# Will this change to a Trainium2 kernel pass its check?

The kernel runs 3 model parts in a row (falcon3, mt5d, qwen306) on the 8 cores of one Trainium2 chip. It is written with Tile and Bass and kept as a source tree under src/, which a build step joins into one file. The check builds it, runs it in the instruction-level simulator with the race detector on, and compares the outputs with a reference. The source before the change passes.

## The change

~~~diff
--- a/src/falcon3/load.py
+++ b/src/falcon3/load.py
@@ -40,11 +40,11 @@
         mark = k.w.load(w, *paired(k, w[:, 2 * lo:2 * hi, :], "falcon3_w_" + n, 2 * group + lo, 2 * group + hi))
         if hi == 2:
             p.ffn_in.setdefault(group, []).append(mark)
-def down(k, part, pieces):
+def down(k, part, pieces, which=None):
     p = k.f
     lo, hi = DOWN[part:part + 2]
     src = k.ins["falcon3_w_down"].rearrange("(k p) n -> p k n", p=128)[:, :, 128 * lo:128 * hi]
     n = 8 // pieces
-    for j in range(0, 8, n):
+    for j in range(0, 8, n) if which is None else [n * i for i in which]:
         p.down_in[part] += n * [k.w.load(p.down[part], p.down[part][:, j:j + n, :], src[:, j:j + n, :])]
 
--- a/src/mt5d/ffn.py
+++ b/src/mt5d/ffn.py
@@ -42,13 +42,12 @@
 def own_tokens(k):
     p, at = k.m, ds(k.rank * OWN, OWN)
     k.pool.tensor_copy(p.o_mix[:], p.mix_all[1][:, 0:6, at])
-    return k.G.up(k.pool.tensor_copy(p.o_x[:], p.x[:, :, at]))
-def own(k, banks, after, beside):
+    k.G.up(k.pool.tensor_copy(p.o_x[:], p.x[:, :, at]))
+def own(k, banks, beside):
     p, c = k.m, k.c
     a, col, row = (k.bank[i] for i in banks)
     split = "p (r m) n -> p r m n"
-    k.P.wait(after)
-    k.V.wait(k.P.up(out.product(k, out.side_by_side(a, OWN), p.wco, p.o_mix, range(6), 0, OWN)), after)
+    k.V.wait(k.P.up(out.product(k, out.side_by_side(a, OWN), p.wco, p.o_mix, range(6), 0, OWN)))
     beside(0)
     x_in = k.V.up(k.dve.tensor_tensor(p.o_x[:], a[:, 0:144].rearrange("p (i n) -> p i n", i=6), p.o_x[:], ALU.add))
     k.A.wait(x_in)
@@ -64,7 +63,6 @@
     k.V.wait(ready)
     k.P.wait(k.V.up(k.dve.tensor_scalar(p.diag[:], c.ident_f[0:OWN, 0:OWN], r, None, ALU.mult)))
     k.V.wait(k.P.up(k.pe.matmul(row[:, 0:OWN], c.ones_f[0:OWN, :], p.diag[:], start=True, stop=True)))
-    beside(2)
     k.V.up(k.dve.tensor_tensor(p.o_h[:], p.o_g[:], row[:, 0:OWN].unsqueeze(1).to_broadcast([128, 6, OWN]), ALU.mult))
 def products(k, m):
     p = k.m
--- a/src/mt5d/load.py
+++ b/src/mt5d/load.py
@@ -10,6 +10,15 @@
     dst = getattr(k.m, "w" + name)
     src = k.ins["mt5d_w_" + name][:, ds(k.head * 128, 128)].rearrange("(c p m) n -> m p c n", p=128, m=2)
     k.m.w_in["w" + name] = [k.w.load(dst, dst[:, m::2, :], src[m]) for m in range(2)]
+def attentions(k, beside):
+    head_columns(k, "q")
+    memory(k)
+    for i, name in enumerate(("k", "v", "cq")):
+        head_columns(k, name)
+        beside(i)
+    memory_columns(k, "ck")
+    memory_columns(k, "cv")
+    plain(k, "wo", "w_o")
 def memory(k):
     p = k.m
     p.w_in["mem"] = [k.w.load(p.mem, p.mem[:], k.ins["mt5d_mem"].rearrange("(p t) d -> p t d", t=5))]
@@ -17,11 +26,4 @@
     dst = getattr(k.m, "w" + name)
     src = k.ins["mt5d_w_" + name][:, ds(k.head * 128, 128)].rearrange("(p kt) n -> p kt n", kt=6)
     k.m.w_in["w" + name] = [k.w.load(dst, dst[:], src)]
-def source(k):
-    memory(k)
-    memory_columns(k, "ck")
-    memory_columns(k, "cv")
-def heads(k):
-    for n in ("q", "k", "v", "cq"):
-        head_columns(k, n)
 
--- a/src/schedule.py
+++ b/src/schedule.py
@@ -41,8 +41,8 @@
     for t in range(2):
         with Section(k):
             if t == 0:
-                k.w.hold_sent(p.mix[1])
-                load.gate_up(k, 0, "up", 0, 1)
+                k.w.hold_sent(p.mix[0])
+                load.gate_up(k, 0, "up")
             wo.run(k, t)
         wo.send(k, t)
     with Section(k):
@@ -52,9 +52,8 @@
     wo.send_squares(k)
     wo.send_residual(k)
     with Section(k):
-        k.w.hold_sent(p.x1g[1])
+        k.w.hold_sent(p.x1g[0])
         k.w.depth = 4
-        load.gate_up(k, 0, "up", 1, 2)
         load.gate_up(k, 1)
         ffn.start(k)
         for group in (2, 3):
@@ -64,35 +63,32 @@
         ffn.finish(k, lambda: tables(k, SILU))
         down.first(k)
         down.product(k, (4, 5))
-        m_load.heads(k)
-        m_load.source(k)
-        load.down(k, 1, 4)
+        m_load.attentions(k, lambda i: load.down(k, 1, 4, ((0,), (1,), (2, 3))[i]))
     down.send(k, 0)
 def mt5d(k):
     p = k.m
     with Section(k):
         qkv.gained(k, ("wq", "wk", "wv"), "mt5d_g_a")
-        qkv.gained(k, ("wcq",), "mt5d_g_c")
         down.others(k, 6)
-        memory.turn(k, range(5), (4, 5, 7, 0, 1))
+        memory.turn(k, (0, 1, 2), (4, 5, 7))
     with Section(k):
         tables(k, LN_EXP)
         p.norm.square(p.y0[:], reduce.add_up(k, 0, 2))
-        memory.keys(k, (4, 5))
+        memory.turn(k, (3, 4), (0, 1))
     qkv.send(k, p.y0)
     with Section(k):
         k.w.hold(p.norm.factors(k.bank[3]))
-        m_load.plain(k, "wo", "w_o")
-        q_load.keys(k, 0, 4)
+        q_load.keys(k, 0, 6)
+        qkv.gained(k, ("wcq",), "mt5d_g_c")
+        memory.keys(k, (4, 5))
+    qkv.send_factors(k)
+    with Section(k):
         memory.values(k, 6, 0, 4, k.A, k.act.copy)
         memory.values(k, 7, 4, 5, k.V, k.dve.tensor_copy)
-    qkv.send_factors(k)
-    with Section(k):
-        down.product(k, (6,), by_dve=True)
     with Section(k):
         m_attention.run(k)
         k.w.hold(p.mix_in)
-        q_load.keys(k, 4, 8)
+        q_load.keys(k, 6, 8)
         m_load.plain(k, "wco", "w_co")
         m_load.paired(k, "gate", "w_gate")
         m_load.paired(k, "up", "w_up")
@@ -101,6 +97,7 @@
     m_attention.send(k, 0)
     with Section(k):
         k.turner.run(k, 8, (0, 1, 2, 5))
+        down.product(k, (6,), by_dve=True)
         reduce.copy(k)
         q_attention.zeros(k)
         q_qkv.gains(k)
@@ -115,11 +112,12 @@
         k.turner.run(k, 8, (4, 5, 6))
         down.product(k, (7,))
     with Section(k):
+        m_ffn.own_tokens(k)
         k.w.hold(m_ffn.first(k, lambda: tables(k, GELU)))
         q_load.values(k, 2, 8)
     m_ffn.send_next(k)
     with Section(k):
-        m_ffn.own(k, (4, 5, 6), m_ffn.own_tokens(k), lambda i: down.product(k, (8 + i,), by_dve=i == 0))
+        m_ffn.own(k, (4, 5, 6), lambda i: down.product(k, (8 + i,), by_dve=i == 0))
         tables(k, LN_EXP)
     qkv.send(k, p.o_h)
     down.send(k, 1)
@@ -128,12 +126,11 @@
     with Section(k):
         q_load.rest(k)
         q_qkv.take_x(k, 4)
-        tiles = [(11, down.fill(k, 11))]
+        tiles = [(10, down.fill(k, 10))]
         q_qkv.run(k, 4, 5, 6, 7)
-        units = [m_ffn.products(k, 0)]
+        tiles.append((11, down.fill(k, 11)))
         q_attention.scores(k, 4, 5, 6)
-        units.append(m_ffn.products(k, 1))
-        tiles.append((14, down.fill(k, 14)))
+        units = [m_ffn.products(k, m) for m in range(2)]
         q_attention.turned(k, 4, 5, 6)
         q_attention.mixed(k, 4)
         q_ffn.parts(k, p.wo, p.mix, 2, 7, p.part[0], p.mix_in, p.w_in["wo"])
@@ -145,7 +142,7 @@
         m_ffn.rest(k, units, (4, 5, 6))
         for i, full in tiles:
             down.move(k, i, k.bank[i % 4], full)
-        down.product(k, (12, 13, 15))
+        down.product(k, (12, 13, 14, 15))
         tables(k, LN_EXP)
     m_ffn.send(k)
     down.send(k, 2)
~~~

## Review

The diff changes src/schedule.py in hunks that start at old lines 41 to 145. Which sections, bank numbers and holds does the unchanged schedule set around the first of those hunks?

~~~text
$ cat -n src/schedule.py | sed -n '30,109p'
30	        load.gate_up(k, 0, "gate")
31	        k.c.make_rest(k)
32	        front.run(k)
33	    attention.send(k, 0)
34	    with Section(k):
35	        attention.second(k)
36	    attention.send(k, 1)
37	    with Section(k):
38	        k.c.turn_cols(k, k.bank[6])
39	        front.own_x(k)
40	        warm(k, 4, 11)
41	    for t in range(2):
42	        with Section(k):
43	            if t == 0:
44	                k.w.hold_sent(p.mix[1])
45	                load.gate_up(k, 0, "up", 0, 1)
46	            wo.run(k, t)
47	        wo.send(k, t)
48	    with Section(k):
49	        wo.squares(k)
50	        wo.residual(k)
51	        warm(k, 4, 14)
52	    wo.send_squares(k)
53	    wo.send_residual(k)
54	    with Section(k):
55	        k.w.hold_sent(p.x1g[1])
56	        k.w.depth = 4
57	        load.gate_up(k, 0, "up", 1, 2)
58	        load.gate_up(k, 1)
59	        ffn.start(k)
60	        for group in (2, 3):
61	            load.gate_up(k, group)
62	        load.down(k, 0, 4)
63	        k.w.depth = 6
64	        ffn.finish(k, lambda: tables(k, SILU))
65	        down.first(k)
66	        down.product(k, (4, 5))
67	        m_load.heads(k)
68	        m_load.source(k)
69	        load.down(k, 1, 4)
70	    down.send(k, 0)
71	def mt5d(k):
72	    p = k.m
73	    with Section(k):
74	        qkv.gained(k, ("wq", "wk", "wv"), "mt5d_g_a")
75	        qkv.gained(k, ("wcq",), "mt5d_g_c")
76	        down.others(k, 6)
77	        memory.turn(k, range(5), (4, 5, 7, 0, 1))
78	    with Section(k):
79	        tables(k, LN_EXP)
80	        p.norm.square(p.y0[:], reduce.add_up(k, 0, 2))
81	        memory.keys(k, (4, 5))
82	    qkv.send(k, p.y0)
83	    with Section(k):
84	        k.w.hold(p.norm.factors(k.bank[3]))
85	        m_load.plain(k, "wo", "w_o")
86	        q_load.keys(k, 0, 4)
87	        memory.values(k, 6, 0, 4, k.A, k.act.copy)
88	        memory.values(k, 7, 4, 5, k.V, k.dve.tensor_copy)
89	    qkv.send_factors(k)
90	    with Section(k):
91	        down.product(k, (6,), by_dve=True)
92	    with Section(k):
93	        m_attention.run(k)
94	        k.w.hold(p.mix_in)
95	        q_load.keys(k, 4, 8)
96	        m_load.plain(k, "wco", "w_co")
97	        m_load.paired(k, "gate", "w_gate")
98	        m_load.paired(k, "up", "w_up")
99	        m_load.plain(k, "down", "w_down")
100	        load.down(k, 2, 4)
101	    m_attention.send(k, 0)
102	    with Section(k):
103	        k.turner.run(k, 8, (0, 1, 2, 5))
104	        reduce.copy(k)
105	        q_attention.zeros(k)
106	        q_qkv.gains(k)
107	    with Section(k):
108	        cross.run(k)
109	        k.w.hold(p.mix_in)
~~~

The schedule shows down.product tile 6 moved out of its own section, q_load.keys widened to 0..6 before the hold on p.mix_in, and the wo load moved into attentions. Following down.product and down.fill in the diff: which banks and parts do tiles 6, 10, 11, 12 and 14 use in src/falcon3/down.py?

~~~text
$ cat -n src/falcon3/down.py | sed -n '1,70p'
1	from src.common.tokens import pairs
2	from src.falcon3.config import DOWN, MT5, SPLIT
3	def move(k, i, b, full, by_dve=False):
4	    p = k.f
5	    line, copy = (k.V, k.dve.tensor_copy) if i % 2 or by_dve else (k.A, k.act.copy)
6	    part, first = p.part[(i >= MT5) + (i >= SPLIT)], (24 * i if i < MT5 else 32 * (i - MT5) if i < SPLIT else 32 * (i - SPLIT))
7	    line.wait(full)
8	    for at, n in ((0, 24), (24, 8)) if i >= MT5 else ((0, 24),):
9	        src = b[:, 8 * at:8 * at + 8 * n].rearrange("p (s n) -> p s n", s=8)
10	        last = copy(part[:, :, first + at:first + at + n], src)
11	    p.bank_free[i % 4] = line.up(last)
12	def matmul(k, i, j):
13	    p, n = k.f, 256 if i >= MT5 else 192
14	    part = next(g for g in range(3) if i < DOWN[g + 1])
15	    k.P.wait(p.hid_in[j], p.down_in[part][j])
16	    return k.pe.matmul(k.bank[i % 4][:, 0:n], p.down[part][:, j, pairs(i - DOWN[part])], p.hid[:, j, 0:n], start=j == 0, stop=j == 7)
17	def others(k, bank):
18	    p, b = k.f, k.bank[bank]
19	    for i in range(MT5):
20	        for j in range(8):
21	            mm = k.pe.matmul(b[:, 64 * i:64 * i + 64], p.down[0][:, j, pairs(i)], p.hid[:, j, 192:256], start=i == 0 and j == 0, stop=j == 7,
22	                             skip_group_check=True)
23	    k.A.wait(k.P.up(mm))
24	    out = p.part[1][:, :, 128:176].rearrange("p s (i n) -> p s i n", i=MT5)
25	    k.A.up(k.act.copy(out, b[:, 0:384].rearrange("p (i s n) -> p s i n", i=MT5, s=8)))
26	def first(k):
27	    p = k.f
28	    k.P.wait(*(p.bank_free[i] for i in range(4)))
29	    for j in range(8):
30	        for i in range(4):
31	            mm = matmul(k, i, j)
32	            if j == 7:
33	                move(k, i, k.bank[i], k.P.up(mm))
34	def fill(k, i):
35	    k.P.wait(k.f.bank_free[i % 4])
36	    for j in range(8):
37	        mm = matmul(k, i, j)
38	    return k.P.up(mm)
39	def product(k, tiles, by_dve=False):
40	    for i in tiles:
41	        move(k, i, k.bank[i % 4], fill(k, i), by_dve)
42	def send(k, i):
43	    k.x.scatter(k.f.part_in[i][:], k.f.part[i][:], "R p S f -> S p R f")
~~~

Tile i uses bank i mod 4, and move writes p.part[0], p.part[1] or p.part[2], chosen by MT5 and SPLIT. The diff drops beside(2), which was tile 10, from own before down.send(k, 1), and moves tile 10 after it. Which values do SPLIT, DOWN and MT5 have, and where are they used?

~~~text
$ grep -rnE 'SPLIT|MT5\b|DOWN\b|part_in|f\.part\b' src
src/schedule.py:189:    into = (*f.mix_all, *f.x1_all, f.ssq_all, f.x1_own, *f.part_in, m.h_all, m.r_all, *m.mix_all, m.part_in, m.next_in, q.sum1, q.sum2)
src/qwen306/plan.py:40:        self.part = [E.take(f"q_part{i}", [128, 128], BF16, live) for i in range(2)]
src/common/stages.py:1:F_FRONT, F_ATT, F_WO, F_WO2, F_FFN, F_FFN2, F_DOWN, F_DOWN2 = range(8)
src/mt5d/reduce.py:7:    k.V.wait(added(k, b[:, 0:144], lambda s: p.part_in[:, s, :]))
src/mt5d/plan.py:2:from src.common.stages import F_DOWN, F_DOWN2, F_FFN, F_FFN2, F_FRONT, F_WO2, M_CO, M_CROSS, M_FFN, M_MID, M_OUT, M_QKV, M_SELF, Q_ATT, Q_FFN, Q_OUT, Q_QKV
src/mt5d/plan.py:8:        self.memT = A.take("m_memT", [128, 6, 640], BF16, (F_DOWN, M_QKV))
src/mt5d/plan.py:27:        self.part_in = B.take("m_part_in", [128, 8, 144], BF16, (M_FFN, Q_OUT))
src/mt5d/plan.py:29:        self.part = B.take("m_part", [128, 8, 6, 24], BF16, (M_SELF, Q_OUT))
src/mt5d/ffn.py:98:    k.x.scatter(k.m.part_in[:], k.m.part[:].rearrange("p s i n -> p s (i n)"), "R p S f -> S p R f")
src/falcon3/down.py:2:from src.falcon3.config import DOWN, MT5, SPLIT
src/falcon3/down.py:6:    part, first = p.part[(i >= MT5) + (i >= SPLIT)], (24 * i if i < MT5 else 32 * (i - MT5) if i < SPLIT else 32 * (i - SPLIT))
src/falcon3/down.py:8:    for at, n in ((0, 24), (24, 8)) if i >= MT5 else ((0, 24),):
src/falcon3/down.py:13:    p, n = k.f, 256 if i >= MT5 else 192
src/falcon3/down.py:14:    part = next(g for g in range(3) if i < DOWN[g + 1])
src/falcon3/down.py:16:    return k.pe.matmul(k.bank[i % 4][:, 0:n], p.down[part][:, j, pairs(i - DOWN[part])], p.hid[:, j, 0:n], start=j == 0, stop=j == 7)
src/falcon3/down.py:19:    for i in range(MT5):
src/falcon3/down.py:24:    out = p.part[1][:, :, 128:176].rearrange("p s (i n) -> p s i n", i=MT5)
src/falcon3/down.py:25:    k.A.up(k.act.copy(out, b[:, 0:384].rearrange("p (i s n) -> p s i n", i=MT5, s=8)))
src/falcon3/down.py:43:    k.x.scatter(k.f.part_in[i][:], k.f.part[i][:], "R p S f -> S p R f")
src/falcon3/reduce.py:3:from src.falcon3.config import MT5, OUT, SPLIT
src/falcon3/reduce.py:8:        k.V.wait(added(k, b[:, 0:144], lambda s: p.part_in[0][:, s, :], x1[:, 0:MT5, 0:24]))
src/falcon3/reduce.py:11:        k.V.wait(added(k, b[:, 0:192], lambda s: p.part_in[2][:, s, :], x1[:, SPLIT:OUT, :]))
src/falcon3/reduce.py:12:        return k.V.up(k.dve.tensor_copy(p.y0T[:, SPLIT:OUT, :], b[:, 0:192].rearrange("p (i n) -> p i n", n=32)))
src/falcon3/reduce.py:13:    added(k, b[:, 0:128], lambda s: p.part_in[1][:, s, 0:128], x1[:, MT5:SPLIT, :])
src/falcon3/reduce.py:14:    k.V.wait(added(k, b[:, 128:176], lambda s: p.part_in[1][:, s, 128:176], x1[:, 0:MT5, 24:32], first=False))
src/falcon3/reduce.py:15:    k.dve.tensor_copy(p.y0T[:, MT5:SPLIT, :], b[:, 0:128].rearrange("p (i n) -> p i n", n=32))
src/falcon3/reduce.py:16:    return k.V.up(k.dve.tensor_copy(p.y0T[:, 0:MT5, 24:32], b[:, 128:176].rearrange("p (i n) -> p i n", n=8)))
src/falcon3/reduce.py:18:    k.G.up(k.pool.tensor_copy(k.f.y0T[:, 0:MT5, 0:24], k.m.y0[:]))
src/falcon3/reduce.py:22:    for (lo, hi), bank, (line, copy) in zip((((0, 4), (4, SPLIT)), ((SPLIT, 12), (12, OUT)))[i], banks, ((k.A, k.act.copy), (k.V, k.dve.tensor_copy))):
src/falcon3/reduce.py:23:        b, n, at = k.bank[bank].bitcast(BF16), hi - lo, lo - SPLIT * i
src/falcon3/reduce.py:34:    got, first, n = by_token(k.y0_all[i][:, :]), 128 * SPLIT * i, (128 * SPLIT, 128 * (OUT - SPLIT))[i]
src/falcon3/config.py:5:MT5 = 6
src/falcon3/config.py:6:DOWN = (0, 6, 12, 16)
src/falcon3/config.py:7:SPLIT = 10
src/falcon3/plan.py:2:from src.falcon3.config import DOWN, OUT, PARTS, SPLIT
src/falcon3/plan.py:3:from src.common.stages import F_ATT, F_DOWN, F_FFN, F_FFN2, F_FRONT, F_WO, F_WO2, M_CO, M_FFN, M_MID, M_OUT, M_QKV, M_SELF, Q_FFN, Q_OUT
src/falcon3/plan.py:17:        self.down = [C.take(f"f_down{i}", [128, 8, 128 * (DOWN[i + 1] - DOWN[i])], BF16, (F_FFN, M_CO)) for i in range(3)]
src/falcon3/plan.py:25:        self.part_in = [r.take(f"f_part_in{i}", [128, 8, n], BF16, live) for i, (r, n, live) in enumerate(zip(
src/falcon3/plan.py:26:            (E0, A, A), PARTS, ((F_DOWN, M_QKV), (M_CO, Q_OUT), (M_CO, Q_OUT))))]
src/falcon3/plan.py:27:        self.part = [E1.take(f"f_part{i}", [128, 8, n], BF16, (F_DOWN, last)) for i, (n, last) in enumerate(zip(PARTS, (M_SELF, Q_FFN, Q_FFN)))]
(44 lines in all)
~~~

SPLIT is 10, so part 1 holds tiles 6 to 9 (4 x 32 = 128 columns, then 48), and tile 10 belongs to part 2, sent last; losing beside(2) does not starve send 1. Where are hold, hold_sent, depth and load of k.w, and Section, which the diff relies on, defined?

~~~text
$ grep -rnE 'def (hold|hold_sent|load|wait|up)\b|\bdepth\b|class |def keys|def gained|def turn\b|def own_tokens|def turned|def values' src
src/schedule.py:17:        k.w.depth = 6
src/schedule.py:56:        k.w.depth = 4
src/schedule.py:63:        k.w.depth = 6
src/qwen306/plan.py:3:class Plan:
src/qwen306/attention.py:28:def turned(k, A, B, C):
src/qwen306/ffn.py:4:def parts(k, w, src, depth, bank, out, after, loaded):
src/qwen306/ffn.py:7:    k.A.wait(columns(k, b, w, src, 8, depth, 16))
src/qwen306/cache.py:2:class Turner:
src/qwen306/load.py:14:def keys(k, lo, hi):
src/qwen306/load.py:19:def values(k, lo, hi):
src/common/products.py:4:def columns(k, bank, w, src, tiles, depth, tokens, how=pairs, at=0):
src/common/products.py:6:        for j in range(depth):
src/common/products.py:8:                             start=at == 0 and i == 0 and j == 0, stop=j == depth - 1, skip_group_check=True)
src/common/arena.py:11:class Arena:
src/common/arena.py:35:class Region:
src/common/lines.py:1:class Counter:
src/common/lines.py:5:    def up(self, ins, by=1, line=None):
src/common/lines.py:13:class Line(Counter):
src/common/lines.py:17:    def up(self, ins):
src/common/lines.py:23:    def wait(self, *marks):
src/common/lines.py:32:class Engine:
src/common/lines.py:44:class Section:
src/common/stream.py:3:class Stream:
src/common/stream.py:7:        self.depth, self.marks, self.held = 4, [], []
src/common/stream.py:8:    def load(self, tensor, dst, src):
src/common/stream.py:11:        if len(self.marks) >= self.depth:
src/common/stream.py:12:            self.line.wait(self.marks[-self.depth])
src/common/stream.py:19:    def hold(self, *marks):
src/common/stream.py:21:    def hold_sent(self, tensor):
src/common/stream.py:25:class Batch:
src/common/stream.py:28:    def load(self, tensor, dst, src):
src/common/consts.py:14:class Consts:
src/common/consts.py:41:    def load(self, k):
src/common/exchange.py:10:class Exchange:
src/common/norms.py:20:class Columns:
src/common/kernel.py:10:class Kernel:
src/mt5d/plan.py:3:class Plan:
src/mt5d/memory.py:2:def turn(k, tiles, banks):
src/mt5d/memory.py:12:def keys(k, banks):
src/mt5d/memory.py:21:def values(k, bank, lo, hi, line, copy):
(48 lines in all)
~~~

That grep gave src/common/stream.py:3-28 for load, hold and hold_sent. The diff changes hold_sent to p.mix[0] and p.x1g[0], and moves the wo load ahead of the hold on p.norm.factors. What do hold and hold_sent wait for, and does load itself protect a reused destination?

~~~text
$ cat -n src/common/stream.py | sed -n '1,40p'
1	from src.common.lines import Counter
2	DEPTH = 6
3	class Stream:
4	    def __init__(self, k):
5	        self.k, self.line = k, k.S
6	        self.slots = [Counter(k, f"w{i}") for i in range(DEPTH)]
7	        self.depth, self.marks, self.held = 4, [], []
8	    def load(self, tensor, dst, src):
9	        slot = self.slots[len(self.marks) % DEPTH]
10	        self.line.wait((slot, slot.n))
11	        if len(self.marks) >= self.depth:
12	            self.line.wait(self.marks[-self.depth])
13	        mark = slot.up(self.line.eng.dma_start(out=dst, in_=src), 16, self.line)
14	        self.marks.append(mark)
15	        for touched in ((tensor.name, True), *self.held):
16	            self.k.section.touch(mark, *touched)
17	        self.held = []
18	        return mark
19	    def hold(self, *marks):
20	        self.line.wait(*marks)
21	    def hold_sent(self, tensor):
22	        sp = self.line.eng
23	        sp.clobber_nop([sp.lower_ap(tensor[:])])
24	        self.held.append((tensor.name, True))
25	class Batch:
26	    def __init__(self, k, name, line):
27	        self.k, self.count, self.tensors, self.line = k, Counter(k, name), set(), line
28	    def load(self, tensor, dst, src):
29	        self.count.up(self.line.eng.dma_start(out=dst, in_=src), 16, self.line)
30	        self.tensors.add(tensor.name)
31	    def close(self):
32	        mark = (self.count, self.count.n)
33	        for name in self.tensors:
34	            self.k.section.touch(mark, name, True)
35	        return mark
~~~

Needed too are the lifetimes of the destinations named in the diff (wo, wq, wcq, mem, wck, o_x, o_h). In which region and from which stage to which stage does src/mt5d/plan.py, named by the SPLIT grep, place each one?

~~~text
$ cat -n src/mt5d/plan.py | sed -n '1,55p'
1	from src.common.arena import BF16, F32
2	from src.common.stages import F_DOWN, F_DOWN2, F_FFN, F_FFN2, F_FRONT, F_WO2, M_CO, M_CROSS, M_FFN, M_MID, M_OUT, M_QKV, M_SELF, Q_ATT, Q_FFN, Q_OUT, Q_QKV
3	class Plan:
4	    def __init__(self, a):
5	        self.w_in = {}
6	        A = a.region("A", 24, 15)
7	        self.mem = A.take("m_mem", [128, 5, 768], BF16, (F_FFN, M_QKV))
8	        self.memT = A.take("m_memT", [128, 6, 640], BF16, (F_DOWN, M_QKV))
9	        A = a.region("A", 0, 24)
10	        self.wo = A.take("m_wo", [128, 6, 768], BF16, (F_FFN, M_CROSS))
11	        self.wco = A.take("m_wco", [128, 6, 768], BF16, (M_QKV, M_FFN))
12	        self.x = A.take("m_x", [128, 6, 192], F32, (M_MID, M_FFN))
13	        self.sq = a.region("A", 45.75).take("m_sq", [128, 6, 192], BF16, (M_MID, M_FFN))
14	        self.h = a.region("E", 8).take("m_h", [128, 6, 192], BF16, (M_MID, M_CROSS))
15	        D = a.region("D")
16	        for n in ("wck", "wcv", "wq", "wk", "wv", "wcq"):
17	            setattr(self, n, D.take("m_" + n, [128, 6, 128], BF16, (F_FRONT, M_CROSS)))
18	        self.ck = D.take("m_ck", [128, 640], BF16, (F_FRONT, M_CROSS))
19	        self.cv = D.take("m_cv", [128, 5, 128], BF16, (F_FRONT, M_CROSS))
20	        B = a.region("B0")
21	        self.gate = B.take("m_gate", [128, 6, 256], BF16, (F_FFN2, Q_FFN))
22	        self.up = B.take("m_up", [128, 6, 256], BF16, (F_FFN2, Q_FFN))
23	        self.down = B.take("m_down", [128, 2, 768], BF16, (F_FFN2, Q_FFN))
24	        self.h_all = B.take("m_h_all", [128, 8, 144], BF16, (M_QKV, Q_FFN))
25	        self.r_all = B.take("m_r_all", [128, 8, 24], F32, (M_QKV, M_FFN))
26	        self.mix_all = [t.take(f"m_mix_all{i}", [128, 8, 192], BF16, (M_SELF, M_FFN)) for i, t in enumerate((B, D))]
27	        self.part_in = B.take("m_part_in", [128, 8, 144], BF16, (M_FFN, Q_OUT))
28	        self.next_in = B.take("m_next_in", [128, 8, 96], BF16, (M_FFN, Q_QKV))
29	        self.part = B.take("m_part", [128, 8, 6, 24], BF16, (M_SELF, Q_OUT))
30	        self.next = B.take("m_next", [128, 6, 16], BF16, (M_FFN, Q_ATT))
31	        self.hid = B.take("m_hid", [128, 2, 192], BF16, (M_FFN, Q_FFN))
32	        self.l_x = B.take("m_l_x", [128, 6, 16], F32, (M_FFN, M_FFN))
33	        self.l_sq, self.l_h = (B.take("m_l_" + n, [128, 6, 16], BF16, (M_FFN, M_FFN)) for n in ("sq", "h"))
34	        self.l_r, self.l_g = (B.take("m_l_" + n, [128, w], F32, (M_FFN, M_FFN)) for n, w in (("r", 16), ("g", 64)))
35	        self.l_act = B.take("m_l_act", [128, 32], F32, (M_FFN, M_FFN))
36	        self.l_hid = B.take("m_l_hid", [128, 2, 16], BF16, (M_FFN, M_FFN))
37	        self.act = [B.take(f"m_act{i}", [128, 192], F32, (M_FFN, Q_FFN)) for i in range(2)]
38	        self.o_mix = B.take("m_o_mix", [128, 6, 24], BF16, (M_FFN, M_FFN))
39	        self.o_x, self.o_g = (B.take("m_o_" + n, [128, 6, 24], F32, (M_CROSS, Q_OUT)) for n in "xg")
40	        self.o_sq, self.o_h = (B.take("m_o_" + n, [128, 6, 24], BF16, (M_FFN, Q_FFN)) for n in ("sq", "h"))
41	        self.diag = B.take("m_diag", [24, 24], F32, (M_FFN, Q_FFN))
42	        S = a.region("S", 4, 4)
43	        live = (F_DOWN2, Q_FFN)
44	        self.y0 = S.take("m_y0", [128, 6, 24], BF16, live)
45	        self.ysq = S.take("m_ysq", [128, 6, 24], BF16, live)
46	        self.r = S.take("m_r", [128, 24], F32, live)
47	        self.small = S.take("m_small", [128, 24], F32, live)
48	        self.qk = S.take("m_qk", [128, 2, 192], BF16, live)
49	        self.mix = S.take("m_mix", [128, 192], BF16, live)
50	        self.inv = S.take("m_inv", [128, 192], F32, live)
51	        self.memT_in, self.cv_in = [], []
52	        S = a.region("S", 13, 8)
53	        self.vT = S.take("m_vT", [128, 192], BF16, (M_QKV, M_SELF))
54	        self.v = S.take("m_v", [128, 2, 128], BF16, (M_QKV, M_SELF))
55	        self.p = [S.take(f"m_p{g}", [128, n], BF16, (M_SELF, M_SELF)) for g, n in enumerate((128, 128, 192))]
~~~

hold waits for given marks on the load line, hold_sent clobbers one tensor, and load itself waits for its slot and depth. m_wo is at A 0 from F_FFN, m_mem at A 24. Which falcon3 tiles lie in region A, and until which stage, in src/falcon3/plan.py?

~~~text
$ cat -n src/falcon3/plan.py | sed -n '1,60p'
1	from src.common.arena import BF16, F32
2	from src.falcon3.config import DOWN, OUT, PARTS, SPLIT
3	from src.common.stages import F_ATT, F_DOWN, F_FFN, F_FFN2, F_FRONT, F_WO, F_WO2, M_CO, M_FFN, M_MID, M_OUT, M_QKV, M_SELF, Q_FFN, Q_OUT
4	EARLY = (F_FRONT, F_FRONT)
5	class Plan:
6	    def __init__(self, a):
7	        self.ffn_in = {}
8	        A = a.region("A")
9	        self.x_rows = A.take("f_x_rows", [128, 2, 2048], BF16, EARLY)
10	        self.xT = A.take("f_xT", [128, 16, 256], BF16, EARLY)
11	        self.wq, self.wk, self.wv = (A.take(f"f_w{n}", [128, 16, 256], BF16, EARLY) for n in "qkv")
12	        self.wo = A.take("f_wo", [128, 16, 256], BF16, (F_FRONT, F_WO2))
13	        B = a.region("B0"), a.region("B1")
14	        self.gate, self.up = ([r.take(f"f_{n}{g}", [128, 4, 1024], BF16, (F_FRONT, F_FFN)) for g in range(4)] for r, n in zip(B, ("gate", "up")))
15	        C = a.region("C")
16	        self.down_in = [[], [], []]
17	        self.down = [C.take(f"f_down{i}", [128, 8, 128 * (DOWN[i + 1] - DOWN[i])], BF16, (F_FFN, M_CO)) for i in range(3)]
18	        self.x_gained = a.region("C").take("f_x_gained", [128, 2, 256], F32, (F_FRONT, F_WO2))
19	        E = a.region("E")
20	        self.mix_all = [E.take(f"f_mix_all{t}", [128, 8, 256], BF16, (F_ATT, F_WO2)) for t in range(2)]
21	        self.x1_all = [E.take(f"f_x1_all{t}", [128, 8, 256], BF16, (F_WO, F_FFN2)) for t in range(2)]
22	        self.x1_own = E.take("f_x1_own", [128, 8, 64], BF16, (F_WO2, Q_FFN))
23	        self.ssq_all = E.take("f_ssq_all", [8, 256], F32, (F_WO, F_FFN))
24	        E0, E1, A = a.region("E"), a.region("E", 8), a.region("A", 40)
25	        self.part_in = [r.take(f"f_part_in{i}", [128, 8, n], BF16, live) for i, (r, n, live) in enumerate(zip(
26	            (E0, A, A), PARTS, ((F_DOWN, M_QKV), (M_CO, Q_OUT), (M_CO, Q_OUT))))]
27	        self.part = [E1.take(f"f_part{i}", [128, 8, n], BF16, (F_DOWN, last)) for i, (n, last) in enumerate(zip(PARTS, (M_SELF, Q_FFN, Q_FFN)))]
28	        self.junk = a.region("E", 8).take("f_junk", [128, 2048], BF16, EARLY)
29	        S = a.region("S", 0, 8)
30	        self.q, self.k, self.v = (S.take(f"f_{n}", [128, 2, 256], BF16, (F_FRONT, F_ATT)) for n in "qkv")
31	        self.mix = [S.take(f"f_mix{t}", [128, 256], BF16, (F_ATT, F_WO2)) for t in range(2)]
32	        self.x_ownT = S.take("f_x_ownT", [128, 2, 256], BF16, (F_FRONT, F_WO2))
33	        self.rbc = S.take("f_rbc", [128, 256], F32, (F_FRONT, F_FFN2))
34	        self.small = S.take("f_small", [128, 16], F32, (F_FRONT, F_FFN))
35	        F = a.region("S", 8, 9)
36	        self.t1, self.t2 = (F.take(f"f_t{i}", [128, 2, 256], F32, EARLY) for i in (1, 2))
37	        self.tables = F.take("f_tables", [128, 2, 256], F32, EARLY)
38	        self.cos_rows, self.sin_rows = (F.take(f"f_{n}_rows", [128, 2, 128], BF16, EARLY) for n in ("cos", "sin"))
39	        self.diag = F.take("f_diag", [128, 2, 128], F32, EARLY)
40	        self.gain, self.gain_raw = F.take("f_gain", [128, 16], F32, EARLY), F.take("f_gain_raw", [128, 16], BF16, EARLY)
41	        W = a.region("S", 8, 8)
42	        self.x1f = [W.take(f"f_x1f{t}", [128, 2, 128], F32, (F_WO, F_FFN)) for t in range(2)]
43	        self.x1g = [W.take(f"f_x1g{t}", [128, 256], BF16, (F_WO, F_FFN)) for t in range(2)]
44	        self.sq = [W.take(f"f_sq{t}", [128, 256], BF16, (F_WO, F_WO2)) for t in range(2)]
45	        self.x1b = W.take("f_x1b", [128, 8, 64], BF16, (F_WO, F_FFN))
46	        self.ssq = W.take("f_ssq", [1, 256], F32, (F_WO, F_FFN))
47	        self.diag2 = W.take("f_diag2", [128, 2, 128], F32, (F_WO, F_FFN))
48	        T = a.region("S", 17, 4)
49	        self.p = [T.take(f"f_p{t}", [128, 256], BF16, (F_ATT, F_ATT)) for t in range(2)]
50	        self.pT = [T.take(f"f_pT{t}", [128, 2, 128], BF16, (F_ATT, F_ATT)) for t in range(2)]
51	        self.plain = a.region("S", 20).take("f_plain", [128, 2, 256], BF16, EARLY)
52	        self.x_own = a.region("S", 19).take("f_x_own", [128, 2, 256], BF16, (F_FRONT, F_ATT))
53	        self.hid = a.region("S", 0).take("f_hid", [128, 8, 256], BF16, (F_FFN, M_CO))
54	        self.act = [a.region("S", 4 + 3 * t).take(f"f_act{t}", [128, 256], F32, (F_FFN, F_FFN2)) for t in range(2)]
55	        self.glu = [a.region("S", 16 + 2 * t).take(f"f_glu{t}", [128, 2, 256], F32, (F_FFN, F_FFN2)) for t in range(2)]
56	        Y = a.region("S", 8, 5)
57	        self.y0T = Y.take("f_y0T", [128, 16, 32], BF16, (F_DOWN, Q_OUT))
58	        self.y0r = [Y.take(f"f_y0r{i}", [32, 128 * n], BF16, (M_OUT, Q_OUT)) for i, n in enumerate((SPLIT, OUT - SPLIT))]
~~~

m_wo and m_mem are placed by stage; q_load.keys now asks for the range 0 to 6 before the hold on p.mix_in, instead of 0 to 4. The class grep named Turner in src/qwen306/cache.py. What orders the reuse of its banks?

~~~text
$ cat -n src/qwen306/cache.py | sed -n '1,50p'
1	from src.common.arena import BF16
2	class Turner:
3	    def __init__(self, k):
4	        self.next = 0
5	    def run(self, k, count, banks):
6	        p, free = k.q, {}
7	        for i in range(count):
8	            b, bank = self.next, banks[i % len(banks)]
9	            self.next += 1
10	            ps = k.bank[bank].bitcast(BF16)
11	            k.P.wait(free.get(bank), p.w_in["k_rows"][b // 2])
12	            for t in range(4):
13	                full = k.pe.transpose(ps[:, 128 * t:128 * t + 128], p.k_rows[b // 2][:, b % 2, t, :], k.c.ident[:])
14	            line, copy = (k.A, k.act.copy) if b % 5 in (1, 3) else (k.V, k.dve.tensor_copy)
15	            line.wait(k.P.up(full))
16	            free[bank] = line.up(copy(p.kT[:, b, :], ps[:, 0:512]))
17	        return list(free.values())
~~~

The class grep found keys and values in src/qwen306/load.py, at lines 14 and 19; Turner reads k_rows. Which destination does each key load write, and does it wait for the turner?

~~~text
$ cat -n src/qwen306/load.py | sed -n '1,50p'
1	def paired(k, name, source):
2	    dst = getattr(k.q, name)
3	    src = k.ins["qwen306_" + source].rearrange("(c p m) n -> p c (m n)", p=128, m=2)
4	    k.q.w_in[name] = [k.w.load(dst, dst[:].rearrange("p (c m) n -> p c (m n)", m=2), src)]
5	def plain(k, name, source):
6	    dst = getattr(k.q, name)
7	    k.q.w_in[name] = [k.w.load(dst, dst[:], k.ins["qwen306_" + source].rearrange("(k p) n -> p k n", p=128))]
8	def past(k, name, source, lo, hi):
9	    src = k.ins[source].rearrange("b o (p t) d -> p (b o) (t d)", p=128)
10	    for h in range(lo, hi):
11	        dst = getattr(k.q, name)[h]
12	        mark = k.w.load(dst, dst[:].rearrange("p b t d -> p b (t d)"), src[:, 2 * h:2 * h + 2, :])
13	        k.q.w_in.setdefault(name, []).append(mark)
14	def keys(k, lo, hi):
15	    past(k, "k_rows", "qwen306_k_past", lo, hi)
16	def front(k, names):
17	    for n in names:
18	        paired(k, "w" + n, "w_" + n)
19	def values(k, lo, hi):
20	    past(k, "v_past", "qwen306_v_past", lo, hi)
21	def rest(k):
22	    plain(k, "wo", "w_o")
23	    paired(k, "gate", "w_gate")
24	    paired(k, "up", "w_up")
~~~

Each key load waits for nothing of the turner, k_rows[h] is its own destination; f_part_in1 and 2 are taken in turn from region A, from 40 on. m_mem and m_memT occupy A 24 to 39 (2 x 7.5 KiB) until M_QKV. Where does src/qwen306/plan.py, seen in the SPLIT grep, place k_rows, and from which stage?

~~~text
$ cat -n src/qwen306/plan.py | sed -n '1,60p'
1	from src.common.arena import BF16, F32
2	from src.common.stages import F_FFN2, M_CO, M_FFN, M_OUT, M_SELF, Q_ATT, Q_FFN, Q_OUT, Q_QKV
3	class Plan:
4	    def __init__(self, a):
5	        self.w_in = {}
6	        B = a.region("B1")
7	        self.v_past, self.k_rows = ([B.take(f"q_{n}{h}", [128, 2, 4, 128], BF16, (F_FFN2 + 1, last)) for h in range(8)]
8	                                    for n, last in (("v_past", Q_ATT), ("k_rows", Q_QKV)))
9	        self.kT = a.region("A", 24).take("q_kT", [128, 16, 512], BF16, (M_SELF, Q_ATT))
10	        C = a.region("C")
11	        self.gate, self.up = (C.take("q_" + n, [128, 8, 384], BF16, (M_FFN, Q_FFN)) for n in ("gate", "up"))
12	        self.sum1 = a.region("X").take("q_sum1", [128, 8, 128], BF16, (M_CO, Q_OUT))
13	        self.sum2 = a.region("B0", 29.5).take("q_sum2", [128, 8, 128], BF16, (M_CO, Q_OUT))
14	        A = a.region("A")
15	        self.wq = A.take("q_wq", [128, 8, 256], BF16, (M_CO, Q_OUT))
16	        self.wk = A.take("q_wk", [128, 8, 128], BF16, (M_CO, Q_OUT))
17	        self.wv = A.take("q_wv", [128, 8, 128], BF16, (M_CO, Q_OUT))
18	        self.wo = A.take("q_wo", [128, 2, 1024], BF16, (M_OUT, Q_OUT))
19	        self.down = A.take("q_down", [128, 3, 1024], BF16, (M_OUT, Q_OUT))
20	        E = a.region("E", 0, 8)
21	        live = (M_CO, Q_OUT)
22	        self.qpad = E.take("q_qpad", [128, 16, 32], BF16, live)
23	        self.qrow = E.take("q_qrow", [128, 4, 32], BF16, live)
24	        self.x = E.take("q_x", [128, 8, 16], F32, live)
25	        self.x0 = E.take("q_x0", [128, 8, 16], BF16, live)
26	        self.h = E.take("q_h", [128, 8, 16], BF16, live)
27	        self.sq = E.take("q_sq", [128, 8, 16], BF16, live)
28	        self.r = E.take("q_r", [128, 16], F32, live)
29	        self.col = E.take("q_col", [16, 1], F32, live)
30	        self.u, self.usq, self.ur, self.t, self.gain, self.gain_cos = (
31	            E.take("q_" + n, [128, 48], F32, live) for n in ("u", "usq", "ur", "t", "gain", "gain_cos"))
32	        self.inv = E.take("q_inv", [128, 32], F32, live)
33	        self.k = E.take("q_k", [128, 16], BF16, live)
34	        self.v = E.take("q_v", [16, 128], BF16, live)
35	        self.s2 = E.take("q_s2", [128, 16], F32, live)
36	        self.small = E.take("q_small", [128, 8], F32, live)
37	        self.p = E.take("q_p", [128, 528], BF16, live)
38	        self.pT = E.take("q_pT", [128, 5, 32], BF16, live)
39	        self.mix = E.take("q_mix", [128, 2, 16], BF16, live)
40	        self.part = [E.take(f"q_part{i}", [128, 128], BF16, live) for i in range(2)]
41	        self.g = E.take("q_g", [128, 2, 48], F32, live)
42	        self.act = E.take("q_act", [128, 48], F32, live)
43	        self.hid = E.take("q_hid", [128, 3, 16], BF16, live)
44	        S = a.region("S", 13, 5)
45	        self.y2T = S.take("q_y2T", [128, 8, 16], BF16, (Q_FFN, Q_OUT))
46	        self.y2r = S.take("q_y2r", [16, 1024], BF16, (Q_FFN, Q_OUT))
~~~

k_rows is in B1, 16 to 32 KiB, clear of mem. A new hazard: in the section of schedule line 102, turner.run uses banks (0, 1, 2, 5), and the moved tile 6 uses bank 2 (6 mod 4) waiting for bank_free[2], p.hid_in and p.down_in. Do up, wait or Section in src/common/lines.py order accesses inside one section by themselves?

~~~text
$ cat -n src/common/lines.py | sed -n '1,80p'
1	class Counter:
2	    def __init__(self, k, name):
3	        self.k, self.sem, self.n, self.base, self.clocks = k, k.tc.alloc_semaphore(name), 0, 0, {}
4	        k.counters.append(self)
5	    def up(self, ins, by=1, line=None):
6	        ins.then_inc(self.sem, by)
7	        self.n += by
8	        self.clocks[self.n] = dict(line.seen)
9	        return self, self.n
10	def implies(mark, other):
11	    (who, n), (c, m) = mark, other
12	    return n >= m if who is c else who.clocks[n].get(c, 0) >= m
13	class Line(Counter):
14	    def __init__(self, k, eng, name):
15	        super().__init__(k, name)
16	        self.eng, self.seen, self.name, self.open = eng, {}, name, set()
17	    def up(self, ins):
18	        mark = super().up(ins, 1, self)
19	        for touched in self.open:
20	            self.k.section.touch(mark, *touched)
21	        self.open = set()
22	        return mark
23	    def wait(self, *marks):
24	        for m in marks:
25	            if m is None:
26	                continue
27	            who, n = m
28	            if n > who.base and n > self.seen.get(who, 0):
29	                self.eng.wait_ge(who.sem, n - who.base)
30	                for c, v in (*who.clocks[n].items(), (who, n)):
31	                    self.seen[c] = max(v, self.seen.get(c, 0))
32	class Engine:
33	    def __init__(self, line):
34	        self.line = line
35	    def __getattr__(self, name):
36	        method, line = getattr(self.line.eng, name), self.line
37	        def call(*args, **kw):
38	            named = (("out" if i == 0 else "", a) for i, a in enumerate(args))
39	            for key, a in (*named, *kw.items()):
40	                if hasattr(a, "tensor"):
41	                    line.open.add((a.tensor.name, key in ("out", "accum_out")))
42	            return method(*args, **kw)
43	        return call
44	class Section:
45	    def __init__(self, k):
46	        self.k, self.done, self.last = k, {}, {}
47	    def __enter__(self):
48	        for c in self.k.counters:
49	            c.base = c.n
50	        self.body = self.k.tc.tile_critical(done=self.done)
51	        self.body.__enter__()
52	        self.k.section = self
53	        return self
54	    def touch(self, mark, name, writes):
55	        who, n = mark
56	        self.last.setdefault((name, writes), {})[who] = n
57	    def marks(self, name):
58	        found = dict(self.last.get((name, True), {}))
59	        if not (found and name in self.k.arena.constants):
60	            for who, n in self.last.get((name, False), {}).items():
61	                found[who] = max(n, found.get(who, 0))
62	        found = list(found.items())
63	        return [m for m in found if not any(implies(o, m) for o in found if o is not m)]
64	    def __exit__(self, *exc):
65	        if exc[0] is None:
66	            for c in self.k.counters:
67	                if c.n > c.base:
68	                    self.done[c.sem, c.n - c.base] = []
69	                assert not getattr(c, "open", None), f"{c.name}: no mark behind the uses of {c.open}"
70	            for name in dict.fromkeys(name for name, _ in self.last):
71	                for who, n in self.marks(name):
72	                    self.done.setdefault((who.sem, n - who.base), []).append(self.k.arena.tensors[name][:])
73	        self.k.section = None
74	        return self.body.__exit__(*exc)
~~~

Section gives order only between sections, so inside line 102's section bank 2 has no such wait: the turner copy of b=6 (ACT, 6 mod 5 = 1) is unwaited. The diff also puts own_tokens (Pool, reads p.x) beside m_ffn.first. Does src/mt5d/ffn.py's first write p.x or the tiles that own_tokens touches?

~~~text
$ cat -n src/mt5d/ffn.py | sed -n '1,70p'
1	from src.common import norms
2	from src.common.kernel import ACT, ALU, ds
3	from src.common.tokens import pairs
4	from src.mt5d import out, qkv
5	from src.mt5d.config import DIM, OWN
6	def gain(k, n):
7	    return k.c.col("mt5d_g_m").unsqueeze(3).to_broadcast([128, 3, 2, n])
8	def first(k, behind):
9	    p, c = k.m, k.c
10	    b, u, o = k.bank[1], k.bank[2], k.bank[7]
11	    split = "p (r m) n -> p r m n"
12	    k.P.wait(*p.w_in["wco"])
13	    full = k.P.up(out.product(k, out.side_by_side(b, 16), p.wco, p.mix_all[1], range(6), 0, 16))
14	    k.V.wait(full)
15	    x_in = k.V.up(k.dve.tensor_tensor(p.l_x[:], b[:, 0:96].rearrange("p (i n) -> p i n", i=6), p.x[:, :, 0:16], ALU.add))
16	    k.A.wait(x_in)
17	    sq = k.A.up(k.act.activation(p.l_sq[:], p.l_x[:], ACT.Square))
18	    k.V.wait(x_in)
19	    h = k.V.up(k.dve.tensor_tensor(p.l_h[:].rearrange(split, m=2), p.l_x[:].rearrange(split, m=2), gain(k, 16), ALU.mult))
20	    k.P.wait(sq)
21	    for i in range(6):
22	        mm = k.pe.matmul(k.bank[0][:, 0:16], c.ones[:], p.l_sq[:, i, :], start=i == 0, stop=i == 5)
23	    ready = norms.rsqrt(k, p.l_r[:], k.bank[0][:, 0:16], DIM, k.P.up(mm))
24	    behind()
25	    k.P.wait(h, *p.w_in["gate"], *p.w_in["up"])
26	    for n, w in enumerate(t[:, :, 128 * m:128 * m + 128] for t in (p.gate, p.up) for m in range(2)):
27	        for j in range(6):
28	            mm = k.pe.matmul(u[:, 16 * n:16 * n + 16], w[:, j, :], p.l_h[:, j, :], start=n == 0 and j == 0, stop=j == 5, skip_group_check=True)
29	    k.V.wait(k.P.up(mm), ready)
30	    four = "p (i n) -> p i n"
31	    r = p.l_r[:].unsqueeze(1).to_broadcast([128, 4, 16])
32	    k.A.wait(k.V.up(k.dve.tensor_tensor(p.l_g[:].rearrange(four, i=4), u[:, 0:64].rearrange(four, i=4), r, ALU.mult)))
33	    k.V.wait(k.A.up(k.act.activation(p.l_act[:], p.l_g[:, 0:32], ACT.Gelu_apprx_tanh)))
34	    hid = k.V.up(k.dve.tensor_tensor(p.l_hid[:].rearrange("p m n -> p (m n)"), p.l_act[:], p.l_g[:, 32:64], ALU.mult))
35	    k.P.wait(hid, *p.w_in["down"])
36	    for j in range(2):
37	        for i in range(6):
38	            mm = k.pe.matmul(o[:, 16 * i:16 * i + 16], p.down[:, j, pairs(i)], p.l_hid[:, j, :], start=i == 0 and j == 0, stop=j == 1,
39	                             skip_group_check=True)
40	    k.V.wait(k.P.up(mm))
41	    return k.V.up(k.dve.scalar_tensor_tensor(p.next[:], p.l_x[:], c.core[:], o[:, 0:96].rearrange("p (i n) -> p i n", i=6), ALU.mult, ALU.add))
42	def own_tokens(k):
43	    p, at = k.m, ds(k.rank * OWN, OWN)
44	    k.pool.tensor_copy(p.o_mix[:], p.mix_all[1][:, 0:6, at])
45	    return k.G.up(k.pool.tensor_copy(p.o_x[:], p.x[:, :, at]))
46	def own(k, banks, after, beside):
47	    p, c = k.m, k.c
48	    a, col, row = (k.bank[i] for i in banks)
49	    split = "p (r m) n -> p r m n"
50	    k.P.wait(after)
51	    k.V.wait(k.P.up(out.product(k, out.side_by_side(a, OWN), p.wco, p.o_mix, range(6), 0, OWN)), after)
52	    beside(0)
53	    x_in = k.V.up(k.dve.tensor_tensor(p.o_x[:], a[:, 0:144].rearrange("p (i n) -> p i n", i=6), p.o_x[:], ALU.add))
54	    k.A.wait(x_in)
55	    sq = k.A.up(k.act.activation(p.o_sq[:], p.o_x[:], ACT.Square))
56	    k.V.wait(x_in)
57	    k.V.up(k.dve.tensor_tensor(p.o_g[:].rearrange(split, m=2), p.o_x[:].rearrange(split, m=2), gain(k, OWN), ALU.mult))
58	    k.P.wait(sq)
59	    for i in range(6):
60	        mm = k.pe.matmul(col[0:OWN, 0:1], p.o_sq[:, i, :], c.ones[:, 0:1], start=i == 0, stop=i == 5)
61	    r = p.small[0:OWN, 16:17]
62	    _, ready = norms.power(k, r, col[0:OWN, 0:1], DIM, k.P.up(mm))
63	    beside(1)
64	    k.V.wait(ready)
65	    k.P.wait(k.V.up(k.dve.tensor_scalar(p.diag[:], c.ident_f[0:OWN, 0:OWN], r, None, ALU.mult)))
66	    k.V.wait(k.P.up(k.pe.matmul(row[:, 0:OWN], c.ones_f[0:OWN, :], p.diag[:], start=True, stop=True)))
67	    beside(2)
68	    k.V.up(k.dve.tensor_tensor(p.o_h[:], p.o_g[:], row[:, 0:OWN].unsqueeze(1).to_broadcast([128, 6, OWN]), ALU.mult))
69	def products(k, m):
70	    p = k.m
~~~

m_ffn.first (ffn.py 8-41) only reads p.x and mix_all[1] where own_tokens reads them, so that pair shows no conflict. The bank 2 hazard remains: PE does not wait for the ACT copy of b=6 before tile 6. Does the check of the changed kernel report this race?

## Verdict

1. The change moves down.product tile 6 from its own section (schedule.py 90-91) to directly behind turner.run(k, 8, (0, 1, 2, 5)) inside the section of line 102.
2. Before, the section boundary ordered tile 6's use of its bank against the other users; Section (lines.py 44-74) records uses only for that boundary, and wait and up order only given marks.
3. Turner (cache.py 7-16): bank = banks[i % 4], so i=6 uses bank 2. Its b is likely 6, as the counter starts at 0; 6 % 5 = 1 puts the copy on ACT. The PE waits after it are free[5], the mark of i=3, and the key load of rows 3. Neither covers the copy of b=6; the returned marks are dropped.
4. fill(6) (down.py 34-38) also uses bank 6 % 4 = 2. It waits for bank_free[2], last set by an earlier down move, and for p.hid_in and p.down_in. PE can overwrite bank 2 while ACT still reads the transposes: the hazard likely fires.
5. Closed: tile 10 is in part 2 as SPLIT is 10 (config.py 7), so send 1 lacks nothing; k_rows are separate tiles in B1, away from mem and memT; own_tokens and first both only read p.x and mix_all[1], and own runs in the next section.
6. Open, not read: memory.py's banks, the wo and x1g send order, and the regrouped scores and tile 14. They are judged likely harmless. The bank 2 race weighs most.

Forecast: data race.

## The check

~~~text
tile_stack_falcon3_mt5d_qwen306.py: 41 modules, 1860 lines
E   concourse.bass_interp.WorkerRaceCondition: Worker process crashed during simulation: 2 (exit code 1), 3 (exit code 1), 4 (exit code 1), 5 (exit code 1), 7 (exit code 1), 8 (exit code 1)
E   Worker 2 raised bass_rust.PsumBankConflict: PSUM bank conflict (core 1): Activation READ(bank2) and the earlier PE WRITE(bank2) both use PSUM bank 2, partitions 0-31, and nothing orders them: the earlier instruction is PE instruction #1032 and engine Activation is only synchronized with PE instructions through #1026. Two engines may not access one 2048-byte PSUM bank within the same 32-partition quadrant at the same time, reads included and whether or not their bytes overlap (here partitions 0-127 on PE and 0-127 on Activation): the bank is one single-ported RAM per partition and the hardware does not arbitrate. On trn2 the NEFF runs to completion and NRT reports TRAINIUM_NC_ERROR_TYPE_PSUM_COLLISION (NRT_EXEC_COMPLETED_WITH_ERR, code 1004), a colliding read can return corrupted data and a colliding Activation or DVE write is mostly dropped; measured for every pairing of a PE write, an Activation read or write and a DVE read or write in one block, clean across quadrants and across banks. Order the two with a semaphore wait, or put them on different banks. (neuron-cc's scheduler f
E   Prior Instruction I-2055 :  PE Matmult out=[dt.float32@bank2_set:[[512, 128], [1, 256]]] in=[dt.bfloat16@timed_kernel/f_hid_170_set+256:[[2048, 128], [1, 256]], dt.bfloat16@timed_kernel/f_down1_123_set+768:[[6144, 128], [2, 128]]] start_tensor_calc=False stop_tensor_calc=False tile_size=(128, 128) tile_position=(0, 0)  layer=timed_kernel
E   Current Instruction I-2046 : ACT TensorCopy wait:S[dve]>=81 out=[dt.bfloat16@timed_kernel/q_kT_259_set+3072:[[8192, 128], [1, 512]]] in=[dt.bfloat16@bank2_set:[[1024, 128], [1, 512]]]  update:S[act]++1 layer=timed_kernel
E   Prior WRITE AP: PhysicalAccessPattern(ap=[[512, 128], [1, 256]], offset=0, dtype=dt.float32, dynamic_ap_info=None, memref='bank2', memsetref='bank2_set', shape_register=None, bass_ap=None)
E   Current READ AP: PhysicalAccessPattern(ap=[[1024, 128], [1, 512]], offset=0, dtype=dt.bfloat16, dynamic_ap_info=None, memref='bank2', memsetref='bank2_set', shape_register=None, bass_ap=None)
E   Prior Instruction Traceback:
E     File "test_sim_stack_falcon3_mt5d_qwen306.py", line 1161, in test_tile_stack_falcon3_mt5d_qwen306
E       _rtest()
E     File "test_sim_stack_falcon3_mt5d_qwen306.py", line 867, in test_tile_stack_falcon3_mt5d_qwen306
E       _ret = tile_stack_falcon3_mt5d_qwen306_kernel(tc, ins, outs)
E     File "src/main.py:6, in tile_stack_falcon3_mt5d_qwen306_kernel
E       schedule__run(tc, ins, outs)
E     File "src/schedule.py:190, in schedule__run
E       schedule__mt5d(k)
E     File "src/schedule.py:100, in schedule__mt5d
E       falcon3_down__product(k, (6,), by_dve=True)
E     File "src/falcon3/down.py:41, in falcon3_down__product
E       falcon3_down__move(k, i, k.bank[i % 4], falcon3_down__fill(k, i), by_dve)
E     File "src/falcon3/down.py:37, in falcon3_down__fill
E       mm = falcon3_down__matmul(k, i, j)
E     File "src/falcon3/down.py:16, in falcon3_down__matmul
E       return k.pe.matmul(k.bank[i % 4][:, 0:n], p.down[part][:, j, common_tokens__pairs(i - falcon3_config__DOWN[part])], p.hid[:, j, 0:n], start=j == 0, stop=j == 7)
E     File "src/common/lines.py:42, in call
E       return method(*args, **kw)
E   Current Instruction Traceback:
E     File "test_sim_stack_falcon3_mt5d_qwen306.py", line 1161, in test_tile_stack_falcon3_mt5d_qwen306
E       _rtest()
E     File "test_sim_stack_falcon3_mt5d_qwen306.py", line 867, in test_tile_stack_falcon3_mt5d_qwen306
E       _ret = tile_stack_falcon3_mt5d_qwen306_kernel(tc, ins, outs)
E     File "src/main.py:6, in tile_stack_falcon3_mt5d_qwen306_kernel
E       schedule__run(tc, ins, outs)
E     File "src/schedule.py:190, in schedule__run
E       schedule__mt5d(k)
E     File "src/schedule.py:99, in schedule__mt5d
E       k.turner.run(k, 8, (0, 1, 2, 5))
E     File "src/qwen306/cache.py:16, in run
E       free[bank] = line.up(copy(p.kT[:, b, :], ps[:, 0:512]))
E     File "src/common/lines.py:42, in call
E       return method(*args, **kw)
E   (The other workers' errors are in this exception's `raised`, and on stderr.)
1 failed
~~~

## Finding the cause

The check confirms it: PE matmul of tile 6 writes bank 2, the ACT copy of b=6 reads it, and nothing orders the two. One way out is a list of turner banks without 2. Which lines in src use k.bank directly, so that reduce.copy, zeros and gains in the section can be checked?

~~~text
$ grep -rnE 'k\.bank\[|k\.bank |turner|def (copy|zeros|gains|own_part|take_x)' src
src/schedule.py:38:        k.c.turn_cols(k, k.bank[6])
src/schedule.py:80:        k.w.hold(p.norm.factors(k.bank[3]))
src/schedule.py:99:        k.turner.run(k, 8, (0, 1, 2, 5))
src/schedule.py:112:        k.turner.run(k, 8, (4, 5, 6))
src/schedule.py:144:            down.move(k, i, k.bank[i % 4], full)
src/schedule.py:156:        factor = p.norm.factors(k.bank[6])
src/schedule.py:185:    k.turner = cache.Turner(k)
src/qwen306/attention.py:5:def zeros(k):
src/qwen306/attention.py:12:    b, n = k.bank[C], k.bank[A]
src/qwen306/attention.py:30:    t = k.bank[B].bitcast(BF16)
src/qwen306/attention.py:40:    s = k.bank[C]
src/qwen306/attention.py:46:    o = k.bank[A]
src/qwen306/ffn.py:5:    b = k.bank[bank]
src/qwen306/ffn.py:13:    b = k.bank[bank]
src/qwen306/ffn.py:18:    b = k.bank[bank]
src/qwen306/ffn.py:32:        b = k.bank[banks[h]].bitcast(BF16)
src/qwen306/cache.py:10:            ps = k.bank[bank].bitcast(BF16)
src/qwen306/qkv.py:5:def take_x(k, A):
src/qwen306/qkv.py:7:    b = k.bank[A]
src/qwen306/qkv.py:12:def gains(k):
src/qwen306/qkv.py:21:    b, v = k.bank[B], k.bank[C]
src/qwen306/qkv.py:24:    mark = p.norm.sums(k.bank[A], column=True)
src/qwen306/qkv.py:35:    s_in = k.V.up(k.dve.tensor_scalar(p.r[:], k.bank[A][:, 0:16], scale / DIM, scale * EPS, ALU.mult, ALU.add))
src/qwen306/qkv.py:37:    k.A.wait(k.A.up(k.act.activation(p.col[:], k.bank[A][0:16, 64:65], ACT.Ln, bias=c.eps[0:16, :], scale=1.0 / DIM)))
src/qwen306/qkv.py:39:    n, r = k.bank[A], k.bank[D]
src/common/warm.py:4:        mm = k.pe.matmul(k.bank[bank][:], k.c.zero[:, 0:128], k.c.zero[:], start=True, stop=True)
src/mt5d/reduce.py:6:    b = k.bank[banks[0]]
src/mt5d/reduce.py:9:    b = k.bank[banks[1]].bitcast(BF16)
src/mt5d/cross.py:14:    bank = k.bank[(0, 1, 2, 7)[i]][:, 0:24 * n * len(tiles)]
src/mt5d/cross.py:44:            mm = k.pe.matmul(k.bank[bank][row:row + n, 0:hi - lo], p.qk[half, 0, token:token + n], p.ck[half, lo:hi], start=True, stop=True)
src/mt5d/cross.py:50:    k.dve.reduce_max(m, k.bank[g][:], X)
src/mt5d/cross.py:51:    last = k.V.up(k.dve.reduce_max(m2, k.bank[3 + g][:, 0:128], X))
src/mt5d/cross.py:60:    softmax.exps(k, p.cp[g][:, 0:512], k.bank[g][:], m, scale, ready)
src/mt5d/cross.py:61:    return softmax.exps(k, p.cp[g][:, 512:640], k.bank[3 + g][:, 0:128], m, scale, ready)
src/mt5d/cross.py:66:    full = [k.P.up(out.product(k, out.side_by_side(k.bank[u], 144, 2 * u), w, mix, (2 * u, 2 * u + 1), 0, 144)) for u in range(3)]
src/mt5d/cross.py:67:    side, marks, sq = out.side_by_side(k.bank[7], 48), [], []
src/mt5d/cross.py:73:    q(k, 0, k.bank[6], range(4))
src/mt5d/cross.py:76:    q_in = k.P.up(q(k, 0, k.bank[6], (4, 5)))
src/mt5d/cross.py:80:    q_in = k.A.up(k.act.activation(p.qk[:, 0, 0:128], k.bank[6][:, 0:128], ACT.Copy, scale=SCALE))
src/mt5d/cross.py:81:    factor = norms.rsqrt(k, p.small[:, R:R + 1], k.bank[5][:, 0:1], DIM, sums(k, 0, k.bank[5], sq))
(90 lines in all)
~~~

Finding the free banks in the turner section needs the changed schedule. Which calls now stand in that section?

~~~text
$ cat -n src/schedule.py | sed -n '68,147p'
68	def mt5d(k):
69	    p = k.m
70	    with Section(k):
71	        qkv.gained(k, ("wq", "wk", "wv"), "mt5d_g_a")
72	        down.others(k, 6)
73	        memory.turn(k, (0, 1, 2), (4, 5, 7))
74	    with Section(k):
75	        tables(k, LN_EXP)
76	        p.norm.square(p.y0[:], reduce.add_up(k, 0, 2))
77	        memory.turn(k, (3, 4), (0, 1))
78	    qkv.send(k, p.y0)
79	    with Section(k):
80	        k.w.hold(p.norm.factors(k.bank[3]))
81	        q_load.keys(k, 0, 6)
82	        qkv.gained(k, ("wcq",), "mt5d_g_c")
83	        memory.keys(k, (4, 5))
84	    qkv.send_factors(k)
85	    with Section(k):
86	        memory.values(k, 6, 0, 4, k.A, k.act.copy)
87	        memory.values(k, 7, 4, 5, k.V, k.dve.tensor_copy)
88	    with Section(k):
89	        m_attention.run(k)
90	        k.w.hold(p.mix_in)
91	        q_load.keys(k, 6, 8)
92	        m_load.plain(k, "wco", "w_co")
93	        m_load.paired(k, "gate", "w_gate")
94	        m_load.paired(k, "up", "w_up")
95	        m_load.plain(k, "down", "w_down")
96	        load.down(k, 2, 4)
97	    m_attention.send(k, 0)
98	    with Section(k):
99	        k.turner.run(k, 8, (0, 1, 2, 5))
100	        down.product(k, (6,), by_dve=True)
101	        reduce.copy(k)
102	        q_attention.zeros(k)
103	        q_qkv.gains(k)
104	    with Section(k):
105	        cross.run(k)
106	        k.w.hold(p.mix_in)
107	        q_load.front(k, "q")
108	        q_load.front(k, "kv")
109	        q_load.values(k, 0, 2)
110	    m_attention.send(k, 1)
111	    with Section(k):
112	        k.turner.run(k, 8, (4, 5, 6))
113	        down.product(k, (7,))
114	    with Section(k):
115	        m_ffn.own_tokens(k)
116	        k.w.hold(m_ffn.first(k, lambda: tables(k, GELU)))
117	        q_load.values(k, 2, 8)
118	    m_ffn.send_next(k)
119	    with Section(k):
120	        m_ffn.own(k, (4, 5, 6), lambda i: down.product(k, (8 + i,), by_dve=i == 0))
121	        tables(k, LN_EXP)
122	    qkv.send(k, p.o_h)
123	    down.send(k, 1)
124	def qwen306(k):
125	    p = k.q
126	    with Section(k):
127	        q_load.rest(k)
128	        q_qkv.take_x(k, 4)
129	        tiles = [(10, down.fill(k, 10))]
130	        q_qkv.run(k, 4, 5, 6, 7)
131	        tiles.append((11, down.fill(k, 11)))
132	        q_attention.scores(k, 4, 5, 6)
133	        units = [m_ffn.products(k, m) for m in range(2)]
134	        q_attention.turned(k, 4, 5, 6)
135	        q_attention.mixed(k, 4)
136	        q_ffn.parts(k, p.wo, p.mix, 2, 7, p.part[0], p.mix_in, p.w_in["wo"])
137	    q_ffn.send(k, p.sum1, p.part[0])
138	    with Section(k):
139	        k.w.hold_sent(p.part[0])
140	        q_load.plain(k, "down", "w_down")
141	        tables(k, GELU)
142	        m_ffn.rest(k, units, (4, 5, 6))
143	        for i, full in tiles:
144	            down.move(k, i, k.bank[i % 4], full)
145	        down.product(k, (12, 13, 14, 15))
146	        tables(k, LN_EXP)
147	    m_ffn.send(k)
~~~

reduce.copy in that section lies in src/falcon3/reduce.py, from the SPLIT grep. Does it touch a PSUM bank, and which?

~~~text
$ cat -n src/falcon3/reduce.py | sed -n '1,40p'
1	from src.common.arena import BF16
2	from src.common.products import added
3	from src.falcon3.config import MT5, OUT, SPLIT
4	def add_up(k, i, bank):
5	    p, b = k.f, k.bank[bank]
6	    x1 = p.x1_own[:].rearrange("p r (m n) -> p (r m) n", m=2)
7	    if i == 0:
8	        k.V.wait(added(k, b[:, 0:144], lambda s: p.part_in[0][:, s, :], x1[:, 0:MT5, 0:24]))
9	        return k.V.up(k.dve.tensor_copy(k.m.y0[:], b[:, 0:144].rearrange("p (i n) -> p i n", n=24)))
10	    if i == 2:
11	        k.V.wait(added(k, b[:, 0:192], lambda s: p.part_in[2][:, s, :], x1[:, SPLIT:OUT, :]))
12	        return k.V.up(k.dve.tensor_copy(p.y0T[:, SPLIT:OUT, :], b[:, 0:192].rearrange("p (i n) -> p i n", n=32)))
13	    added(k, b[:, 0:128], lambda s: p.part_in[1][:, s, 0:128], x1[:, MT5:SPLIT, :])
14	    k.V.wait(added(k, b[:, 128:176], lambda s: p.part_in[1][:, s, 128:176], x1[:, 0:MT5, 24:32], first=False))
15	    k.dve.tensor_copy(p.y0T[:, MT5:SPLIT, :], b[:, 0:128].rearrange("p (i n) -> p i n", n=32))
16	    return k.V.up(k.dve.tensor_copy(p.y0T[:, 0:MT5, 24:32], b[:, 128:176].rearrange("p (i n) -> p i n", n=8)))
17	def copy(k):
18	    k.G.up(k.pool.tensor_copy(k.f.y0T[:, 0:MT5, 0:24], k.m.y0[:]))
19	def rows(k, i, banks, after):
20	    p, c = k.f, k.c
21	    k.P.wait(after)
22	    for (lo, hi), bank, (line, copy) in zip((((0, 4), (4, SPLIT)), ((SPLIT, 12), (12, OUT)))[i], banks, ((k.A, k.act.copy), (k.V, k.dve.tensor_copy))):
23	        b, n, at = k.bank[bank].bitcast(BF16), hi - lo, lo - SPLIT * i
24	        for j in range(n):
25	            full = k.pe.transpose(b[0:32, 128 * j:128 * j + 128], p.y0T[:, lo + j, :], c.ident[:])
26	        src = b[0:32, 0:128 * n].rearrange("p (c m n) -> p c m n", c=n // 2, m=2)
27	        dst = p.y0r[i][:, 128 * at:128 * at + 128 * n].rearrange("p (c n m) -> p c m n", c=n // 2, m=2)
28	        line.wait(k.P.up(full))
29	        line.up(copy(dst, src))
30	def send(k, i):
31	    return k.x.to_first(k.y0_all[i][:, :], lambda r: k.y0_all[i][32 * r:32 * r + 32, :], k.f.y0r[i][:])
32	def store(k, i):
33	    by_token = lambda rows: rows.rearrange("(r j) d -> j r d", r=8)
34	    got, first, n = by_token(k.y0_all[i][:, :]), 128 * SPLIT * i, (128 * SPLIT, 128 * (OUT - SPLIT))[i]
35	    for lo, hi, rows in ((0, 24, slice(0, 192)), (24, 32, slice(192, 256))):
36	        out = by_token(k.outs[0][rows, :])
37	        for d in range(0, n, 640 if i == 0 else n):
38	            w = min(n - d, 640 if i == 0 else n)
39	            k.sp.dma_start(out=out[:, :, first + d:first + d + w], in_=got[lo:hi, :, d:d + w], cond=k.is_first)
~~~

The section of lines 98-103 reads no bank outside turner and tile 6: reduce.copy is a Pool copy without one, and the bank grep printed no k.bank line in the bodies of q_attention.zeros and q_qkv.gains. Bank 3 is free there. Does moving the turner from bank 2 to bank 3 remove the conflict?

The message names ACT reading bank 2 (the copy into q_kT at offset 3072 = 6 x 512, so b=6) unordered with PE matmul #1032, which writes bank 2 for tile 6; ACT has seen PE only through #1026. The change moved down.product(k, (6,)) to schedule.py line 100, behind turner.run(k, 8, (0, 1, 2, 5)) in the same section. Turner puts i=6 on banks[6 % 4] = 2, and tile 6 takes 6 % 4 = 2. fill waits for bank_free[2], which the turner does not set, and the turner's returned marks are dropped. PE therefore starts tile 6 while the ACT copy of b=6 may still be reading. Before the change the section boundary ordered the two.

~~~diff
--- a/src/schedule.py
+++ b/src/schedule.py
@@ -96,7 +96,7 @@
         load.down(k, 2, 4)
     m_attention.send(k, 0)
     with Section(k):
-        k.turner.run(k, 8, (0, 1, 2, 5))
+        k.turner.run(k, 8, (0, 1, 3, 5))
         down.product(k, (6,), by_dve=True)
         reduce.copy(k)
         q_attention.zeros(k)
~~~

The conflict on bank 2 should go away, because the turner then uses banks 0, 1, 3 and 5 and tile 6 alone uses bank 2 in this section. The check likely passes; the parts not read, memory.py and the attention order, remain a small risk.

~~~text
tile_stack_falcon3_mt5d_qwen306.py: 41 modules, 1860 lines
Relative error of output 0 in the simulator: 4.505e-03
Relative error of output 1 in the simulator: 7.323e-03
Relative error of output 2 in the simulator: 7.299e-03
1 passed
~~~

## Why

The change moves down.product for tile 6 directly behind turner.run(k, 8, (0, 1, 2, 5)) in one section of src/schedule.py. For i=6 the turner transposes into bank 2, and an ACT copy moves the result to q_kT; tile 6 also takes bank 6 mod 4 = 2. In src/falcon3/down.py, fill passes bank_free[2] to the PE line's wait, a mark that the turner does not set, and the marks that the turner returns are dropped. The check reported PsumBankConflict: nothing ordered the ACT read of bank 2 and PE instruction #1032. With bank 3 for bank 2 in the turner's list as the single edit, the check passed.

Tile 6 and the turner failed on a shared bank 2 inside one section without a wait between them, and held in separate sections or on different banks.

Read before the verdict: src/schedule.py:30-109, src/falcon3/down.py:1-70, src/common/stream.py:1-40, src/mt5d/plan.py:1-55, src/falcon3/plan.py:1-60, src/qwen306/cache.py:1-50, src/qwen306/load.py:1-50, src/qwen306/plan.py:1-60, src/common/lines.py:1-80, src/mt5d/ffn.py:1-70.
